# Will this change to a Trainium2 kernel pass its check?

The kernel runs 3 model parts in a row (aimv2, helium, llama1b) on the 8 cores of one Trainium2 chip. It is written with Tile and Bass and kept as a source tree under src/, which a build step joins into one file. The check builds it, runs it in the instruction-level simulator with the race detector on, and compares the outputs with a reference. The source before the change passes.

## The change

~~~diff
--- a/src/schedule.py
+++ b/src/schedule.py
@@ -103,20 +103,21 @@
         *front(0)[1:], (a_fold.run, a, 2), (a_fold.send, a, 2), (act, a, t0), *rotate(0), (turn, a, t3), (warm, 2, 1),
         (scores, b, 0, 0), (scores, b, 0, 1), (warm, 2, 2), (weights, b, 0, 0), (warm, 2, 1), (weights, b, 0, 1), (turn, a, t0), (warm, 2, 2), *mix(0),
         (down, a, t3), (a_down.send, a, t3), *front(1), (warm, 2, 2),
-        (h_project.run, b, 0), (l_enter.pick, b, c), (l_enter.send, c), (down, a, t0), (a_down.send, a, t0),
+        (h_project.run, b, 0), (l_enter.pick, b, c), (l_enter.send, c),
         (a_fold.run, a, t3), (a_fold.send, a, t3), *rotate(1), keys[0], (scores, b, 1, 0), (scores, b, 1, 1), keys[1],
-        (a_fold.rows, a, 1), (a_fold.rows, a, 2), (warm, 2, 2),
+        (a_fold.rows, a, 1), (a_fold.rows, a, 2),
         (l_enter.gain, c), (l_loads.load_cache, c, "v", [c.xg]), (l_loads.load_back, c, [c.xg]), (l_qkv.products, c, 0), (l_enter.sums, c), (l_enter.roots, c), (l_qkv.products, c, 1),
         (l_outputs.send_rows, a, 1, 2), (l_outputs.send_y1, b, 0),
         (weights, b, 1, 0), (weights, b, 1, 1), (l_qkv.tables, c), (l_qkv.rotate, c), *mix(1), *keys[2:], (a_fold.rows, a, 3),
         (l_outputs.store_y0, a, 1, 2), (l_outputs.store_y1, b, 0),
-        (l_scores.spread, c), *front(2)[:4], (l_scores.scores, c), *front(2)[4:], (a_fold.run, a, t0), (a_fold.rows, a, t0),
-        (l_scores.weights, c), (l_outputs.send_rows, a, 3, 0), (warm, 4, 3),
+        (l_scores.spread, c), *front(2)[:4], (l_scores.scores, c), *front(2)[4:], (l_scores.weights, c), (down, a, t0), (a_down.send, a, t0),
+        (l_outputs.send_rows, a, 3), (warm, 4, 1),
         (h_norm.tables, b, 2), (h_qkv.swap, b, 2), (h_qkv.values, b, 2), (l_mix.turn, c), (h_qkv.rotate, b, 2), (h_project.own_columns, a, b, 2),
-        (warm, 4, 2), (l_mix.values, c), (l_mix.lift, c), (l_mix.send, c), (l_outputs.store_y0, a, 3, 0),
-        (scores, b, 2, 0), (scores, b, 2, 1), (h_project.run, b, 1),
-        (l_outputs.send_y1, b, 1), (weights, b, 2, 0), (weights, b, 2, 1), (warm, 2, 1), *mix(2), (warm, 2, 4),
-        (l_project.run, b, c), (l_project.send, c), (warm, 2, 8), (h_project.run, b, 2), (l_outputs.send_last, b),
-        (l_outputs.store_y1, b, 1), (l_outputs.store_y2, c), (l_outputs.store_last, b),
+        (warm, 4, 2), (l_mix.values, c), (l_mix.lift, c), (l_mix.send, c),
+        (scores, b, 2, 0), (scores, b, 2, 1), (h_project.run, b, 1), (weights, b, 2, 0), (weights, b, 2, 1), (a_fold.run, a, t0), *mix(2),
+        (a_fold.rows, a, t0), (warm, 2, 2),
+        (l_project.run, b, c), (l_project.send, c), (l_outputs.send_y1, b, 1), (l_outputs.send_rows, a, 0),
+        (l_outputs.store_y0, a, 3), (warm, 2, 8), (h_project.run, b, 2), (l_outputs.send_last, b),
+        (l_outputs.store_y2, c), (l_outputs.store_y1, b, 1), (l_outputs.store_y0, a, 0), (l_outputs.store_last, b),
     ]
 
~~~

## Review

The diff moves the fold, rows and output steps of t0 later in the schedule. What does src/schedule.py show about the order list, its helper names and the meaning of a, b, c and t0?

~~~text
$ cat -n src/schedule.py | sed -n '1,80p'
1	from contextlib import ExitStack
2	from src.aimv2 import attention as a_att
3	from src.aimv2 import fold as a_fold
4	from src.aimv2 import loads as a_loads
5	from src.aimv2 import mlp_down as a_down
6	from src.aimv2 import mlp_up as a_up
7	from src.aimv2 import norm as a_norm
8	from src.aimv2 import plan as a_plan
9	from src.aimv2 import project as a_project
10	from src.aimv2 import qkv as a_qkv
11	from src.common import arena, consts, exchange, gains
12	from src.common.core import Core
13	from src.common.play import CUT, play
14	from src.common.warm import warm
15	from src.helium import attention as h_att
16	from src.helium import loads as h_loads
17	from src.helium import norm as h_norm
18	from src.helium import plan as h_plan
19	from src.helium import project as h_project
20	from src.helium import qkv as h_qkv
21	from src.helium import weights as h_weights
22	from src.llama1b import cache as l_cache
23	from src.llama1b import enter as l_enter
24	from src.llama1b import loads as l_loads
25	from src.llama1b import mix as l_mix
26	from src.llama1b import outputs as l_outputs
27	from src.llama1b import plan as l_plan
28	from src.llama1b import project as l_project
29	from src.llama1b import qkv as l_qkv
30	from src.llama1b import scores as l_scores
31	def run(tc, ins, outs):
32	    with ExitStack() as stack:
33	        k = Core(tc, ins, outs, stack)
34	        k.pid = k.nc.gpsimd.partition_id()
35	        a = a_plan.Plan(k.arena)
36	        b = h_plan.Plan(k.arena, a.receive_end)
37	        c = l_plan.Plan(k.arena, b.work_end, b.receive_end)
38	        k.gains = gains.Gains(k.arena, k.consts.end, arena.CONSTS_END)
39	        k.own_slot = (k.pid % 4) * 2
40	        with exchange.opened(tc, a.received + b.received + c.received, 32) as k.exchange, tc.manual_schedule():
41	            play(k, "enter", enter(k, a, b, c))
42	            play(k, "aimv2", aimv2(k, a, b, c))
43	            play(k, "helium", helium(k, a, b, c))
44	def enter(k, a, b, c):
45	    act, dve = k.act, k.dve
46	    return [
47	        (a_loads.load_entry, a),
48	        (consts.first,),
49	        CUT,
50	        (warm, 7, 5), (gains.turn, 7, 1),
51	        CUT,
52	        (a_norm.squares, a, 0, act), (a_norm.squares, a, 1, dve), (a_norm.squares, a, 2, act), (a_norm.squares, a, 3, act),
53	        (a_norm.roots, a, 0, (0,)), (a_norm.scale, a, 0), (a_norm.roots, a, 2, (2, 3)),
54	        (warm, 7, 10), (a_norm.turn, a, 0), (a_norm.copy, a, 0, dve), (warm, 7, 1), (a_norm.turn, a, 1), (a_norm.copy, a, 1, act),
55	        (a_norm.scale, a, 2), (a_qkv.gains, a, dve, range(2)),
56	        (warm, 7, 3), (a_norm.turn, a, 2), (a_norm.copy, a, 2, act), (a_norm.turn, a, 3), (a_norm.copy, a, 3, dve), (warm, 7, 2),
57	        (a_loads.load_rest, a),
58	        (h_loads.load_front, b, 0, []),
59	        (a_qkv.gains, a, act, (2, 3)), (a_qkv.gains, a, dve, range(4, 8)),
60	        (a_qkv.products, a),
61	        (a_qkv.copies, a),
62	        CUT,
63	        (consts.rest,),
64	        CUT,
65	    ]
66	def aimv2(k, a, b, c):
67	    t1, t2, t3, t0 = 1, 2, 3, 0
68	    s, e, w, m, m_send = a_att.scores, a_att.exponents, a_att.weights, a_att.mix, a_att.send
69	    on_dve, on_act = (lambda t: (a_att.copy, a, t, k.dve)), (lambda t: (a_att.copy, a, t, k.act))
70	    o, o_send = a_project.run, a_project.send
71	    gain = lambda lane, w, tiles: (a_up.gains, a, lane, w, tiles)
72	    u, sums, roots, act, turn, down, sq = a_up.products, a_up.sums, a_up.roots, a_up.activate, a_up.turn, a_down.run, a_up.squares
73	    return [
74	        (s, a, t1), (s, a, t2), (s, a, t3), (s, a, t0), (e, a, t1), (e, a, t2), (warm, 4, 2), (w, a, t1), (e, a, t3), (warm, 5, 2),
75	        on_dve(t1), (m, a, t1), (m_send, a, t1), (w, a, t2), (warm, 6, 1), on_act(t2), (e, a, t0), (m, a, t2), (m_send, a, t2),
76	        (w, a, t3), (warm, 5, 2), on_dve(t3), (m, a, t3), (m_send, a, t3), (w, a, t0), (warm, 6, 1), on_act(t0),
77	        (warm, 4, 5), (o, a, t1), (o_send, a, t1), gain(k.dve, a.wg, range(3)), (m, a, t0), (m_send, a, t0), (o, a, t2), (o_send, a, t2),
78	        gain(k.dve, a.wg, range(3, 8)), gain(k.act, a.wu, range(2)), (o, a, t3), (o_send, a, t3),
79	        gain(k.dve, a.wu, range(4, 8)), gain(k.act, a.wu, range(2, 4)),
80	        CUT, (gains.turn, 7, 2), CUT, (warm, 4, 3),
~~~

Lines 31 to 80 showed a, b and c as the plans of aimv2, helium and llama1b, and t0 as tile 0. What do lines 80 to 130 show of the order list before the change around the moved steps?

~~~text
$ cat -n src/schedule.py | sed -n '80,130p'
80	        CUT, (gains.turn, 7, 2), CUT, (warm, 4, 3),
81	        (sq, a, t1, k.dve), (h_loads.load_front, b, 1, [a.sq[1]]), (h_loads.load_back, b, [a.sq[1]]),
82	        (u, a, t1, 0), (sums, a, t1), (roots, a, t1), (u, a, t1, 1), (act, a, t1), (o, a, t0), (o_send, a, t0),
83	        (sq, a, t2, k.dve), (u, a, t2, 0), (sums, a, t2), (roots, a, t2), (turn, a, t1), (warm, 2, 1),
84	        (down, a, t1), (a_down.send, a, t1), (u, a, t2, 1), (act, a, t2), (sq, a, t3, k.act), (h_weights.add_up, b, (0, 1)),
85	        (u, a, t3, 0), (sums, a, t3), (roots, a, t3), (turn, a, t2), (down, a, t2), (a_down.send, a, t2),
86	        (a_fold.run, a, t1), (a_fold.send, a, t1), (h_weights.add_up, b, range(2, 8)),
87	        (u, a, t3, 1), (sq, a, t0, k.act), (h_weights.angles, b), (act, a, t3), (u, a, t0, 0), (sums, a, t0), (roots, a, t0), (u, a, t0, 1),
88	    ]
89	def helium(k, a, b, c):
90	    u, act, turn, down, sq, sums, roots = a_up.products, a_up.activate, a_up.turn, a_down.run, a_up.squares, a_up.sums, a_up.roots
91	    t0, t3 = 0, 3
92	    def rotate(t):
93	        return [(h_norm.tables, b, t), (h_qkv.swap, b, t), (h_qkv.values, b, t), (h_qkv.rotate, b, t), (h_project.own_columns, a, b, t)]
94	    def mix(t):
95	        return [(h_att.mix, b, t, 0), (h_att.mix, b, t, 1), (h_att.send, b, t)]
96	    def front(t):
97	        return [(h_norm.squares, a, b, t), (h_qkv.products, a, b, t, 0), (h_norm.sums, b, t), (h_norm.roots, b, t),
98	                (h_qkv.products, a, b, t, 1), (h_qkv.rounded, b, t)]
99	    scores, weights = h_att.scores, h_att.weights
100	    keys = l_cache.steps(k, c)
101	    return [
102	        *front(0)[:1], (l_loads.load_cache, c, "k", [b.sq[0]]), (l_loads.load_front, c, [b.sq[0]]),
103	        *front(0)[1:], (a_fold.run, a, 2), (a_fold.send, a, 2), (act, a, t0), *rotate(0), (turn, a, t3), (warm, 2, 1),
104	        (scores, b, 0, 0), (scores, b, 0, 1), (warm, 2, 2), (weights, b, 0, 0), (warm, 2, 1), (weights, b, 0, 1), (turn, a, t0), (warm, 2, 2), *mix(0),
105	        (down, a, t3), (a_down.send, a, t3), *front(1), (warm, 2, 2),
106	        (h_project.run, b, 0), (l_enter.pick, b, c), (l_enter.send, c), (down, a, t0), (a_down.send, a, t0),
107	        (a_fold.run, a, t3), (a_fold.send, a, t3), *rotate(1), keys[0], (scores, b, 1, 0), (scores, b, 1, 1), keys[1],
108	        (a_fold.rows, a, 1), (a_fold.rows, a, 2), (warm, 2, 2),
109	        (l_enter.gain, c), (l_loads.load_cache, c, "v", [c.xg]), (l_loads.load_back, c, [c.xg]), (l_qkv.products, c, 0), (l_enter.sums, c), (l_enter.roots, c), (l_qkv.products, c, 1),
110	        (l_outputs.send_rows, a, 1, 2), (l_outputs.send_y1, b, 0),
111	        (weights, b, 1, 0), (weights, b, 1, 1), (l_qkv.tables, c), (l_qkv.rotate, c), *mix(1), *keys[2:], (a_fold.rows, a, 3),
112	        (l_outputs.store_y0, a, 1, 2), (l_outputs.store_y1, b, 0),
113	        (l_scores.spread, c), *front(2)[:4], (l_scores.scores, c), *front(2)[4:], (a_fold.run, a, t0), (a_fold.rows, a, t0),
114	        (l_scores.weights, c), (l_outputs.send_rows, a, 3, 0), (warm, 4, 3),
115	        (h_norm.tables, b, 2), (h_qkv.swap, b, 2), (h_qkv.values, b, 2), (l_mix.turn, c), (h_qkv.rotate, b, 2), (h_project.own_columns, a, b, 2),
116	        (warm, 4, 2), (l_mix.values, c), (l_mix.lift, c), (l_mix.send, c), (l_outputs.store_y0, a, 3, 0),
117	        (scores, b, 2, 0), (scores, b, 2, 1), (h_project.run, b, 1),
118	        (l_outputs.send_y1, b, 1), (weights, b, 2, 0), (weights, b, 2, 1), (warm, 2, 1), *mix(2), (warm, 2, 4),
119	        (l_project.run, b, c), (l_project.send, c), (warm, 2, 8), (h_project.run, b, 2), (l_outputs.send_last, b),
120	        (l_outputs.store_y1, b, 1), (l_outputs.store_y2, c), (l_outputs.store_last, b),
121	    ]
~~~

Lines 101 to 121 showed the old order: down and its send for t0 ran before fold t3, fold t0 ran before l_scores.weights, and one send_rows step named tiles 3 and 0. What does src/aimv2/mlp_down.py show of the tiles, banks and semaphores that down and send use?

~~~text
$ cat -n src/aimv2/mlp_down.py | sed -n '1,70p'
1	from src.aimv2.config import HID
2	from src.common import matmul
3	from src.common.types import P
4	BANKS = (2, 3)
5	def run(k, p, t):
6	    nc = k.nc
7	    k.pe.wait(p.at["turned", t])
8	    for g, (lane, copy) in enumerate(((k.act, nc.scalar.copy), (k.dve, nc.vector.tensor_copy))):
9	        bank = k.bank[BANKS[g]]
10	        k.take(k.pe, BANKS[g])
11	        for i in range(4):
12	            c = (4 * g + i) * P
13	            pairs = [(p.wd[0:w, j, c : c + P], p.hidT[t][0:w, j, :]) for j, (_, w) in enumerate(HID)]
14	            inst = matmul.accumulate(nc, bank[:, i * P : (i + 1) * P], pairs)
15	        n = k.pe.add(inst)
16	        lane.wait(n)
17	        n = lane.add(copy(p.dns[t][:, 4 * g : 4 * g + 4, :], bank[:].rearrange("p (i c) -> p i c", i=4)))
18	        k.give(n, BANKS[g])
19	        lane.over(bank, p.dns[t])
20	    k.pe.over(p.wd, p.hidT[t])
21	def send(k, p, t):
22	    k.exchange.scatter(p.dnR[t][:], p.dns[t][:], "R p S c -> S p R c")
~~~

The down code uses banks 2 and 3. The earlier lines did not show what take and give do. What does src/common/core.py show of them?

~~~text
$ cat -n src/common/core.py | sed -n '1,80p'
1	from src.common.arena import Arena
2	from src.common.consts import Consts
3	from src.common.lanes import Lanes
4	from src.common.stream import Stream
5	class Core(Lanes):
6	    def __init__(self, tc, ins, outs, stack):
7	        super().__init__(tc)
8	        self.nc, self.ins, self.outs = tc.nc, ins, outs
9	        self.arena = Arena(tc.nc, stack)
10	        self.bank = self.arena.bank
11	        self.consts = Consts(self.arena, self.touched)
12	        self.stream = Stream(tc)
13	        self.exchange = None
14	        self.held, self.busy = {}, set()
15	    def take(self, lane, *names):
16	        self.wait_for(lane, *names)
17	        for name in names:
18	            if isinstance(name, int):
19	                assert name not in self.busy, f"bank {name} is still in use"
20	                self.busy.add(name)
21	    def wait_for(self, lane, *names):
22	        assert not self.busy & set(names), f"of banks {names} one is still in use"
23	        lane.wait(*(self.held.get(name) for name in names))
24	    def give(self, mark, *names):
25	        for name in names:
26	            self.held[name] = mark
27	            self.busy.discard(name)
28	        return mark
~~~

The earlier lines did not show where dns and dnR lie. What does src/aimv2/plan.py show of their offsets?

~~~text
$ cat -n src/aimv2/plan.py | sed -n '1,80p'
1	from src.aimv2.config import HIDDEN, KT, TILES, TOKENS
2	from src.common import arena
3	from src.common.places import Places, per
4	from src.common.types import BF16, CORES, F32, P
5	ENTRY = {
6	    **per(TILES, "x", [P, KT * P], BF16),
7	    **per(TILES, "h", [P, KT * P], BF16),
8	    "hT": ([P, KT, TOKENS], BF16),
9	}
10	SQUARES = per(TILES, "sq", [P, KT, P], BF16)
11	WEIGHTS = {
12	    "w1a": ([P, KT // 2, 3, P], BF16),
13	    "w1b": ([P, KT // 2, 3, P], BF16),
14	    "wo": ([P, KT, P], BF16),
15	    "wg": ([P, KT, HIDDEN], BF16),
16	    "wu": ([P, KT, HIDDEN], BF16),
17	    "wd": ([P, 3, KT * P], BF16),
18	}
19	SOFTMAX = {**per(TILES, "P", [P, TOKENS], BF16), **per(TILES, "PT", [P, TILES, P], BF16)}
20	HEADS = {
21	    "qT": ([P, TOKENS], BF16),
22	    "kT": ([P, TOKENS], BF16),
23	    "v": ([P, TILES, P], BF16),
24	}
25	ROWS = {
26	    **per(2, "tanh", [P, HIDDEN], F32),
27	    **per(2, "gate", [P, HIDDEN], F32),
28	    **per(2, "hid", [P, HIDDEN], BF16),
29	}
30	WORK = {
31	    "xs": ([P, TILES, P], BF16),
32	    **per(TILES, "mixs", [P, P], BF16),
33	    **per(TILES, "x1f", [P, P], F32),
34	    **per(TILES, "x1s", [P, P], BF16),
35	    **per(TILES, "ys", [P, P], BF16),
36	    **per(TILES, "yn", [P, P], BF16),
37	    **per(TILES // 2, "ssq", [P, 2], F32),
38	    **per(TILES // 2, "r", [P, 2], F32),
39	    **per(TILES, "nmax", [P, 1], F32),
40	    **per(TILES, "rsum", [P, 1], F32),
41	    **per(TILES, "rinv", [P, 1], F32),
42	    **per(TILES, "mean", [P, 1], F32),
43	    **per(TILES, "rh", [P, 1], F32),
44	    **per(TILES, "c", [P, 1], F32),
45	}
46	DOWN = {**per(TILES, "dns", [P, KT, P], BF16), **per(TILES, "hidT", [P, 3, P], BF16)}
47	RECEIVE = {
48	    **per(TILES, "mixR", [P, CORES, P], BF16),
49	    **per(TILES, "x1R", [P, CORES, P], BF16),
50	    **per(TILES, "dnR", [P, CORES, P], BF16),
51	    **per(TILES - 1, "zR", [P, CORES, P], BF16),
52	    **per(TILES, "yN", [P, CORES, P], BF16),
53	}
54	class Plan(Places):
55	    def __init__(self, arena_):
56	        super().__init__(arena_, "a_")
57	        self.at = {}
58	        self.lay(ENTRY, arena.ENTRY, arena.ENTRY_END)
59	        self.lay(SQUARES, arena.ENTRY_KEYS, arena.ENTRY_END)
60	        self.lay(WEIGHTS, arena.WEIGHTS1, arena.WEIGHTS1_END)
61	        self.lay(SOFTMAX, arena.SOFTMAX1, arena.HEADS1)
62	        self.lay(HEADS, arena.HEADS1, arena.HIDDEN1)
63	        self.lay(WORK, self.lay(ROWS, arena.HIDDEN1, arena.WORK3), arena.WORK3)
64	        self.lay(DOWN, arena.WORK3, arena.WORK3_END)
65	        self.receive_end = self.receive(RECEIVE, arena.RECEIVE, arena.RECEIVE_END)
~~~

core.py lines 15 to 28 showed that take waits only for the mark of the last give on a bank, and plan.py lines 30 to 64 put x1f, ys and yn in WORK and dns and hidT in DOWN. What does src/common/arena.py show of the zone offsets, overlaps and the bank list?

~~~text
$ cat -n src/common/arena.py | sed -n '1,80p'
1	from src.common.types import BF16, F32, P
2	SLAB = 206 * 1024
3	BANKS = 8
4	K = 1024
5	ENTRY, ENTRY_KEYS, ENTRY_END = 0, 16 * K, 24 * K
6	WEIGHTS1, WEIGHTS1_END = 24 * K, 49 * K
7	WORK1, WORK1_END = 49 * K, 88 * K
8	SOFTMAX1 = WORK1
9	HEADS1 = WORK1 + 8 * K
10	HIDDEN1 = WORK1 + 12 * K
11	WORK3, WORK3_END = WORK1_END - 11 * K, WORK1_END
12	WEIGHTS2, WEIGHTS2_END = 88 * K, 112 * K
13	TWIN2, TWIN2_END = WEIGHTS2 + 8 * K, WEIGHTS2 + 16 * K
14	WORK2, WORK2_END = 112 * K, 132 * K
15	CONSTS, CONSTS_END = 132 * K, 136 * K
16	RECEIVE, RECEIVE_END = 136 * K, 206 * K
17	assert RECEIVE_END <= SLAB
18	class Arena:
19	    def __init__(self, nc, stack):
20	        self.nc = nc
21	        self.slab = stack.enter_context(nc.sbuf_tensor("slab", [P, SLAB // 2], BF16))
22	        self.base = nc.sbuf_base - SLAB
23	        self.bank = [stack.enter_context(nc.psum_tensor(f"bank{i}", [P, 512], F32)) for i in range(BANKS)]
24	        self.used = {}
25	    def place(self, name, shape, dtype, at, end=SLAB):
26	        size = 2 if dtype == BF16 else 4
27	        for n in shape[1:]:
28	            size *= n
29	        assert at % 64 == 0 and at + size <= end, (name, at, size, end)
30	        tensor = self.nc.alloc_sbuf_tensor_at(name, list(shape), dtype, offset=self.base + at)
31	        self.used[name] = (at, at + size)
32	        return tensor, -(-(at + size) // 64) * 64
33	    def lay(self, places, at, end, prefix=""):
34	        out = {}
35	        for name, (shape, dtype) in places.items():
36	            out[name], at = self.place(prefix + name, shape, dtype, at, end)
37	        return out, at
38	def wide(bank):
39	    return bank.bitcast(BF16)
~~~

The earlier lines did not show the llama1b tiles. What does src/llama1b/plan.py show of zones that could lie over the aimv2 tiles wd, hidT, dns, x1f, ys or yn?

~~~text
$ cat -n src/llama1b/plan.py | sed -n '1,80p'
1	from src.common import arena
2	from src.common.places import Places
3	from src.common.types import BF16, CORES, F32, P
4	from src.llama1b.config import COLUMNS, FIRST, HEAD, HEADS, KT, OUT, PAIRS, PAST, ROWS, SEQS, TILES
5	CACHE = {
6	    "kc": ([P, SEQS, TILES, HEAD], BF16),
7	    "vc": ([P, SEQS, TILES, HEAD], BF16),
8	    "keysT": ([P, PAIRS, PAST], BF16),
9	}
10	FRONT_A = {"wqkv0": ([P, FIRST, COLUMNS], BF16)}
11	FRONT_B = {"wqkv1": ([P, KT - FIRST, COLUMNS], BF16)}
12	BACK = {"wo": ([P, KT, OUT], BF16)}
13	EARLY = {"cosn": ([SEQS, 32], BF16), "sinn": ([SEQS, 32], BF16), "xs": ([P, 2, SEQS], BF16)}
14	WORK = {
15	    "cosf": ([SEQS, 2, 32], F32),
16	    "sinf": ([SEQS, 2, 32], F32),
17	    "sq": ([P, KT, SEQS], BF16),
18	    "xg": ([P, KT, SEQS], BF16),
19	    "raw": ([SEQS, COLUMNS], F32),
20	    "turnA": ([SEQS, HEADS + 1, HEAD], F32),
21	    "turnB": ([SEQS, HEADS + 1, HEAD], F32),
22	    "turned": ([SEQS, HEADS + 1, HEAD], BF16),
23	    "spread": ([P, PAIRS * (ROWS + 8)], BF16),
24	    "knew": ([P, SEQS], BF16),
25	    "vnew": ([SEQS, HEAD], BF16),
26	    "weights": ([ROWS, PAST + SEQS], BF16),
27	    "weightsT": ([P, TILES, ROWS], BF16),
28	    "ownT": ([SEQS, ROWS], BF16),
29	    "mixT": ([HEAD, ROWS], BF16),
30	    "mixs": ([P, 2, SEQS], BF16),
31	    "ys": ([SEQS, OUT], BF16),
32	    "mean": ([SEQS, 1], F32),
33	    "r": ([SEQS, 1], F32),
34	    "nmax": ([ROWS, 3], F32),
35	    "rsum": ([ROWS, 3], F32),
36	    "rinv": ([ROWS, 1], F32),
37	}
38	RECEIVE = {"xR": ([P, CORES, 2, SEQS], BF16), "mixR": ([P, CORES, 2, SEQS], BF16), "yN": ([SEQS, CORES, OUT], BF16)}
39	class Plan(Places):
40	    def __init__(self, arena_, work_at, receive_at):
41	        super().__init__(arena_, "l_")
42	        self.at = {}
43	        self.lay(CACHE, arena.ENTRY, arena.ENTRY_END)
44	        self.lay(FRONT_A, arena.TWIN2, arena.TWIN2_END)
45	        self.lay(FRONT_B, arena.WEIGHTS1, arena.WEIGHTS1 + 6 * arena.K)
46	        self.lay(BACK, arena.RECEIVE, arena.RECEIVE + 8 * arena.K)
47	        self.lay(EARLY, work_at, arena.WORK2_END)
48	        self.lay(WORK, arena.WORK3, arena.WORK3_END)
49	        self.receive_end = self.receive(RECEIVE, receive_at, arena.RECEIVE_END)
50	    def w_tile(self, i):
51	        return self.wqkv[0][:, i, :] if i < FIRST else self.wqkv[1][:, i - FIRST, :]
~~~

arena.py line 11 and both plans, line 64 for aimv2 and line 48 for llama1b, showed DOWN and the llama1b WORK in the same WORK3 zone, so llama1b tiles can share bytes with dns[0] and hidT[0], whose last use now comes later. Another open hazard is the state of banks 2 and 3 at the moved steps. What sizes do the config files give for that overlap?

~~~text
$ grep -rnE '^[A-Z_0-9, ]+ = |^P = ' src
src/main.py:2:EIGHT = ("core_a", "core_b", "hbm")
src/aimv2/config.py:1:TOKENS, WIDTH, HEAD, HIDDEN = 512, 1024, 128, 352
src/aimv2/config.py:2:TILES = TOKENS // 128
src/aimv2/config.py:3:ORDER = (1, 2, 3, 0)
src/aimv2/config.py:4:KT = WIDTH // 128
src/aimv2/config.py:5:EPS = 1e-05
src/aimv2/config.py:6:SCALE = 0.088388348
src/aimv2/config.py:7:GAIN_A, GAIN_M = 0, 8
src/aimv2/config.py:8:HID = ((0, 128), (128, 128), (256, 96))
src/aimv2/config.py:9:STAT = 0
src/aimv2/plan.py:5:ENTRY = {
src/aimv2/plan.py:10:SQUARES = per(TILES, "sq", [P, KT, P], BF16)
src/aimv2/plan.py:11:WEIGHTS = {
src/aimv2/plan.py:19:SOFTMAX = {**per(TILES, "P", [P, TOKENS], BF16), **per(TILES, "PT", [P, TILES, P], BF16)}
src/aimv2/plan.py:20:HEADS = {
src/aimv2/plan.py:25:ROWS = {
src/aimv2/plan.py:30:WORK = {
src/aimv2/plan.py:46:DOWN = {**per(TILES, "dns", [P, KT, P], BF16), **per(TILES, "hidT", [P, 3, P], BF16)}
src/aimv2/plan.py:47:RECEIVE = {
src/aimv2/fold.py:4:BANK = (4, 2, 2, 2)
src/aimv2/attention.py:5:TURN = (4, 7)
src/aimv2/attention.py:6:MIX = (5, 6)
src/aimv2/mlp_down.py:4:BANKS = (2, 3)
src/aimv2/mlp_up.py:5:GATE, UP = (6, 4, 6, 4), (7, 5, 7, 5)
src/aimv2/mlp_up.py:6:TURN = (0, 1)
src/aimv2/qkv.py:3:Q, K, V = 4, 5, 6
src/common/arena.py:2:SLAB = 206 * 1024
src/common/arena.py:3:BANKS = 8
src/common/arena.py:4:K = 1024
src/common/arena.py:5:ENTRY, ENTRY_KEYS, ENTRY_END = 0, 16 * K, 24 * K
src/common/arena.py:6:WEIGHTS1, WEIGHTS1_END = 24 * K, 49 * K
src/common/arena.py:7:WORK1, WORK1_END = 49 * K, 88 * K
src/common/arena.py:8:SOFTMAX1 = WORK1
src/common/arena.py:9:HEADS1 = WORK1 + 8 * K
src/common/arena.py:10:HIDDEN1 = WORK1 + 12 * K
src/common/arena.py:11:WORK3, WORK3_END = WORK1_END - 11 * K, WORK1_END
src/common/arena.py:12:WEIGHTS2, WEIGHTS2_END = 88 * K, 112 * K
src/common/arena.py:13:TWIN2, TWIN2_END = WEIGHTS2 + 8 * K, WEIGHTS2 + 16 * K
src/common/arena.py:14:WORK2, WORK2_END = 112 * K, 132 * K
src/common/arena.py:15:CONSTS, CONSTS_END = 132 * K, 136 * K
(111 lines in all)
~~~

The listing stopped at 40 of 111 lines and did not reach the llama1b numbers; it showed aimv2 KT as 8 tiles of 128. What are the values of SEQS, COLUMNS, HEADS, HEAD, ROWS, PAST, TILES and PAIRS in src/llama1b/config.py?

~~~text
$ cat -n src/llama1b/config.py | sed -n '1,40p'
1	SEQS, WIDTH, HEAD, HEADS, PAST = 16, 2048, 64, 4, 512
2	KT = 16
3	FIRST = 10
4	TILES = PAST // 128
5	PAIRS = SEQS // 2
6	COLUMNS = (HEADS + 2) * HEAD
7	ROWS = SEQS * HEADS
8	OUT = 256
9	EPS = 1e-06
10	SCALE = 0.125
11	GAIN = 16
12	STAT = 2
~~~

The sizes alone do not show when bytes are written. What does src/llama1b/scores.py show of the tiles and banks that spread, scores and weights write and release before the moved down step?

~~~text
$ cat -n src/llama1b/scores.py | sed -n '1,80p'
1	from src.common import softmax
2	from src.common.arena import wide
3	from src.common.types import ACT, ALU
4	from src.llama1b.config import HEAD, HEADS, PAIRS, PAST, ROWS, SCALE, SEQS
5	TURN, PASTS, NEW = 3, 2, 3
6	def spread(k, c):
7	    nc, pe, act = k.nc, k.pe, k.act
8	    bank, ident = k.bank[TURN], k.consts.ident
9	    k.take(pe, TURN)
10	    pe.wait(c.at["rotated"])
11	    out = wide(bank)[:, 0 : (HEADS + 1) * SEQS].rearrange("p (h b) -> p h b", h=HEADS + 1)
12	    for h in range(HEADS + 1):
13	        for s in range(2):
14	            inst = nc.tensor.transpose(out[s * HEAD : (s + 1) * HEAD, h, :], c.turned[:, h, :], ident[0:SEQS, 0:SEQS])
15	    n = pe.add(inst)
16	    pe.over(c.turned)
17	    act.wait(n)
18	    k.take(act, "llama tables")
19	    matrix = c.spread[:].rearrange("p (j c) -> p j c", j=PAIRS)
20	    for s in range(2):
21	        rows = slice(s * HEAD, (s + 1) * HEAD)
22	        src = out[rows, 0:HEADS, s::2].rearrange("p h j -> p j h")
23	        act.add(nc.scalar.activation(matrix[rows, :, 4 * s : 4 * s + HEADS], src, ACT.Copy, scale=SCALE))
24	    c.at["spread"] = k.give(act.add(nc.scalar.copy(c.knew[:], out[:, HEADS, :])), TURN)
25	    act.over(bank, c.spread, c.knew)
26	def scores(k, c):
27	    nc, pe = k.nc, k.pe
28	    past, new, ident = k.bank[PASTS], k.bank[NEW], k.consts.ident
29	    k.take(pe, PASTS, NEW)
30	    pe.wait(c.at["spread"], *(c.at[x] for x in c.at if x[0] == "keys"))
31	    for j in range(PAIRS):
32	        one = dict(start=j == 0, stop=j == PAIRS - 1)
33	        inst = nc.tensor.matmul(past[0:ROWS, :], c.spread[:, j * ROWS : (j + 1) * ROWS], c.keysT[:, j, :], **one)
34	    c.at["scored"] = pe.add(inst)
35	    for j in range(PAIRS):
36	        nc.tensor.matmul(new[0:ROWS, 0:SEQS], c.spread[:, j * ROWS : (j + 1) * ROWS], c.knew[:], start=j == 0, stop=False)
37	    c.at["scored new"] = pe.add(nc.tensor.matmul(new[0:ROWS, 0:SEQS], ident[0:ROWS, 0:ROWS], k.consts.own_key[:], start=False, stop=True))
38	    pe.over(c.spread, c.knew, c.keysT, past, new)
39	def weights(k, c):
40	    nc, act, dve = k.nc, k.act, k.dve
41	    past, new = k.bank[PASTS], k.bank[NEW]
42	    dve.wait(c.at["scored"])
43	    dve.add(softmax.negated_max(nc, c.nmax[:, 0:1], past[0:ROWS, :]))
44	    dve.wait(c.at["scored new"])
45	    n = dve.add(softmax.negated_max(nc, c.nmax[:, 1:2], new[0:ROWS, 0:SEQS]))
46	    dve.wait(n)
47	    n = dve.add(nc.vector.tensor_tensor(c.nmax[:, 2:3], c.nmax[:, 0:1], c.nmax[:, 1:2], ALU.min))
48	    act.wait(n)
49	    act.add(softmax.exponents(nc, c.weights[:, 0:PAST], past[0:ROWS, :], c.nmax[:, 2:3], c.rsum[:, 0:1]))
50	    n = act.add(softmax.exponents(nc, c.weights[:, PAST:], new[0:ROWS, 0:SEQS], c.nmax[:, 2:3], c.rsum[:, 1:2]))
51	    k.give(n, PASTS, NEW)
52	    act.over(past, new, c.nmax)
53	    dve.wait(n)
54	    n = dve.add(nc.vector.tensor_tensor(c.rsum[:, 2:3], c.rsum[:, 0:1], c.rsum[:, 1:2], ALU.add))
55	    dve.wait(n)
56	    c.at["weighed"] = softmax.divide(k, c.weights[:], c.rsum[:, 2:3], c.rinv[:])
57	    dve.over(c.weights, c.rsum, c.rinv)
~~~

With the sizes of src/llama1b/config.py and plan.py, offsets in WORK3 are: c.weights 7616 to 8672 (512+16 columns of 2 bytes), hidT[0] 8192 to 8960 (4 times 2048, plus 768). By this layout 8192 to 8672 are shared, and the changed order puts l_scores.weights before down t0. Whether divide writes c.weights on DVE after the exponent mark is not yet shown. What do the lines of src/common/softmax.py show about divide, its lane and the tile that it writes?

~~~text
$ grep -rnE . src/common/softmax.py
1:from src.common.types import ACT, ALU, X
2:def negated_max(nc, out, scores):
3:    return nc.vector.tensor_reduce(out, scores, axis=X, op=ALU.max, negate=True)
4:def exponents(nc, out, scores, negated, total):
5:    return nc.scalar.activation(out, scores, ACT.Exp, bias=negated, scale=1.0, accum_out=total)
6:def divide(k, p, total, inverse):
7:    n = k.dve.add(k.nc.vector.reciprocal(inverse, total))
8:    k.dve.wait(n)
9:    return k.dve.add(k.nc.vector.tensor_scalar(p, p, inverse, None, ALU.mult))
~~~

Divide at softmax.py line 9 rewrites c.weights on DVE. The old order read hidT[0] before l_scores.weights; the new one reads it after, at shared bytes 8192 to 8672. Does the check report a bad read, or likely a data race with divide?

## Verdict

1. The change moves a_down.run for t0 from line 106 of src/schedule.py to behind l_scores.weights.
2. arena.py line 11, aimv2 plan.py line 64 and llama1b plan.py line 48 put DOWN and the llama1b WORK at the same start, WORK3. hidT[0] spans bytes 8192 to 8960 (4 * 2048, plus 768). c.weights spans 7616 to 8672 (528 * 2 bytes), so 8192 to 8672 are shared.
3. Before, down t0 had read hidT[0] (mlp_down.py lines 13 to 14) ahead of every llama1b step on line 113. Now scores.py lines 49 to 50 write c.weights first, on 64 rows, over the value of hidT[0].
4. Nothing restores it: the turn of t0 stays at line 104. PE takes banks 2 and 3, given at scores.py line 51 after the exponents, so its first product reads bytes 8192 to 8448 that c.weights now owns.
5. softmax.py line 9 also rewrites c.weights on DVE with no mark that down awaits, a possible data race. It follows a sum and a reciprocal, so the PE read likely comes first.
6. Bank use: scores gives 2 and 3 before down takes them, so that assertion likely holds. The moved fold and the send and store queues remain open, weighed as less likely to matter.
7. The read of foreign bytes weighs most: bad read.

Forecast: bad read.

## The check

~~~text
tile_stack_aimv2_helium_llama1b.py: 44 modules, 1506 lines
E   concourse.bass_interp.WorkerFailure: Worker process crashed during simulation: 1 (exit code 1), 2 (exit code 1), 3 (exit code 1), 4 (exit code 1), 5 (exit code 1), 6 (exit code 1), 7 (exit code 1), 8 (exit code 1)
E   Worker 1 raised RuntimeError: Attempt to read data for sbuf tensor timed_kernel/a_hidT0_199 (id: 110) accessed memory that's potentially conflicting with
E     - timed_kernel/l_weights_308 (debug: Some(OpDebugInfo(OpDebugInfoData { op_name: None, tensorizer_id: None, filename: Some("tile_stack_aimv2_helium_llama1b.py"), lineno: Some(45), bass_funcname: Some("common_arena__Arena.place"), kernel_name: Some("test_tile_stack_aimv2_helium_llama1b:timed_kernel"), 
E    [len(self.mem_ids) = 234]
E   caused by RuntimeError: in instruction I-1993: OpDebugInfo(OpDebugInfoData { op_name: None, tensorizer_id: None, filename: Some("tile_stack_aimv2_helium_llama1b.py"), lineno: Some(260), bass_funcname: Some("common_matmul__accumulate"), kernel_name: Some("test_tile_stack_aimv2_helium_llama1b:timed_kernel"), 
E   (The other workers' errors are in this exception's `raised`, and on stderr.)
1 failed
~~~

## Finding the cause

The run failed at a read of a_hidT0 that found bytes last written through l_weights, in accumulate. A cure can give hidT[0] bytes that the llama1b WORK leaves free. Which lines over src/ use hidT or dns, so that its place may change safely?

~~~text
$ grep -rnE 'hidT|dns\b|\bDOWN\b' src
src/aimv2/plan.py:46:DOWN = {**per(TILES, "dns", [P, KT, P], BF16), **per(TILES, "hidT", [P, 3, P], BF16)}
src/aimv2/plan.py:64:        self.lay(DOWN, arena.WORK3, arena.WORK3_END)
src/aimv2/mlp_down.py:13:            pairs = [(p.wd[0:w, j, c : c + P], p.hidT[t][0:w, j, :]) for j, (_, w) in enumerate(HID)]
src/aimv2/mlp_down.py:17:        n = lane.add(copy(p.dns[t][:, 4 * g : 4 * g + 4, :], bank[:].rearrange("p (i c) -> p i c", i=4)))
src/aimv2/mlp_down.py:19:        lane.over(bank, p.dns[t])
src/aimv2/mlp_down.py:20:    k.pe.over(p.wd, p.hidT[t])
src/aimv2/mlp_down.py:22:    k.exchange.scatter(p.dnR[t][:], p.dns[t][:], "R p S c -> S p R c")
src/aimv2/mlp_up.py:82:    k.act.add(nc.scalar.copy(p.hidT[t][:, 0:2, :], out[:, 0:2, :]))
src/aimv2/mlp_up.py:83:    p.at["turned", t] = k.give(k.act.add(nc.scalar.copy(p.hidT[t][0:96, 2, :], out[0:96, 2, :])), TURN[i])
src/aimv2/mlp_up.py:84:    k.act.over(bank, p.hidT[t])
~~~

dns[0], at bytes 0 to 2048 of WORK3, is also written later in the changed order, over cosf, sinf, sq, xg and raw. Which lines over src/ read or write those llama1b tiles, and does any run after the moved down step?

~~~text
$ grep -rnE 'c\.(cosf|sinf|sq|xg|raw)\b' src
src/schedule.py:109:        (l_enter.gain, c), (l_loads.load_cache, c, "v", [c.xg]), (l_loads.load_back, c, [c.xg]), (l_qkv.products, c, 0), (l_enter.sums, c), (l_enter.roots, c), (l_qkv.products, c, 1),
src/llama1b/enter.py:21:    c.at["gained"] = k.dve.add(k.nc.vector.tensor_tensor(c.xg[:], x, columns, ALU.mult))
src/llama1b/enter.py:22:    k.dve.over(c.xg)
src/llama1b/enter.py:23:    c.at["squared"] = k.dve.add(k.nc.vector.tensor_tensor(c.sq[:], x, x, ALU.mult))
src/llama1b/enter.py:24:    k.dve.over(c.xR, c.sq)
src/llama1b/enter.py:29:    c.at["summed"] = k.pe.add(matmul.accumulate(k.nc, bank[0:SEQS, 0:1], [(c.sq[:, i, :], column) for i in range(KT)]))
src/llama1b/enter.py:30:    k.pe.over(c.sq, bank)
src/llama1b/qkv.py:9:        pool.add(g.tensor_copy(c.cosf[:, i, :], c.cosn[:]))
src/llama1b/qkv.py:10:        pool.add(g.tensor_scalar(c.sinf[:, i, :], c.sinn[:], sign, None, ALU.mult))
src/llama1b/qkv.py:12:    pool.over(c.cosn, c.sinn, c.cosf, c.sinf, c.spread)
src/llama1b/qkv.py:19:    pairs = [(c.xg[:, i, :], c.w_tile(i)) for i in tiles]
src/llama1b/qkv.py:21:    k.pe.over(c.xg, *c.wqkv, bank)
src/llama1b/qkv.py:24:        c.at["raw"] = k.give(k.act.add(nc.scalar.activation(c.raw[:], bank[0:SEQS, 0:COLUMNS], ACT.Copy, scale=c.r[:])), BANK)
src/llama1b/qkv.py:25:        k.act.over(bank, c.r, c.raw)
src/llama1b/qkv.py:28:    heads = c.raw[:, 0 : N * HEAD].rearrange("b (h s e) -> b h s e", h=N, s=2)
src/llama1b/qkv.py:29:    cos = c.cosf[:].unsqueeze(1).to_broadcast([SEQS, N, 2, 32])
src/llama1b/qkv.py:35:        sin = c.sinf[:, s, :].unsqueeze(1).to_broadcast([SEQS, N, 32])
src/llama1b/qkv.py:37:    c.at["vnew"] = dve.add(nc.vector.tensor_copy(c.vnew[:], c.raw[:, N * HEAD :]))
src/llama1b/qkv.py:38:    dve.over(c.raw, c.cosf, c.sinf, c.vnew)
~~~

Bank order at the moved fold and rows steps of t0 was left open, as both use bank 4. Which lines over src/helium take, give or hold banks?

~~~text
$ grep -rnE 'k\.(take|give)\(|^(BANK|BANKS|TURN|MIX|[A-Z, ]+) = [0-9(]' src/helium
src/helium/norm.py:4:BANK = (0, 1)
src/helium/norm.py:7:    k.take(k.dve, ("sq", t % 2))
src/helium/norm.py:13:    k.take(k.pe, number)
src/helium/norm.py:16:    b.at["summed", t] = k.give(n, ("sq", t % 2))
src/helium/norm.py:21:    n = k.give(k.dve.add(norms.add_eps(nc.vector, b.mean[t][:], bank[:, 0:1], EPS)), BANK[t % 2])
src/helium/norm.py:33:    k.take(k.pe, number)
src/helium/norm.py:42:    b.at["tabled", t] = k.give(n, number)
src/helium/config.py:1:TOKENS, HEAD, HEADS = 384, 128, 2
src/helium/config.py:3:KT = 8
src/helium/config.py:4:OUT = 256
src/helium/config.py:6:COLUMNS = 512
src/helium/config.py:7:EPS = 1e-06
src/helium/config.py:8:SCALE = 0.088388348
src/helium/config.py:9:GAIN = 0
src/helium/config.py:10:STAT = 1
src/helium/project.py:4:BANK = (2, 5, 4)
src/helium/project.py:11:    k.take(k.pe, number)
src/helium/project.py:19:    b.at["projected", t] = k.give(k.act.add(nc.scalar.copy(b.ys[t][:], out)), number)
src/helium/attention.py:5:SCORES, TURN = ((4, 5), (4, 5), (6, 7)), (0, 1)
src/helium/attention.py:11:    k.take(k.pe, number)
src/helium/attention.py:18:    k.take(k.act, ("P", slot(t, h)))
src/helium/attention.py:21:    k.give(n, number)
src/helium/attention.py:29:    k.take(k.pe, number)
src/helium/attention.py:33:    k.give(n, ("P", slot(t, h)))
src/helium/attention.py:35:    k.take(k.dve, ("PT", slot(t, h)))
src/helium/attention.py:37:    b.at["copied", i] = k.give(k.dve.add(nc.vector.tensor_copy(turned[:, 0 : t + 1, :], out)), number)
src/helium/attention.py:42:    k.take(k.pe, number)
src/helium/attention.py:45:    k.give(n, ("PT", slot(t, h)))
src/helium/attention.py:48:    k.give(k.act.add(nc.scalar.copy(b.mixs[t][:, h, :], bank[:, 0:P])), number)
src/helium/weights.py:6:        k.take(k.act, "gains2")
src/helium/qkv.py:4:RAW, SWAPPED = (4, 4, 6), (5, 5, 7)
src/helium/qkv.py:13:        k.take(k.pe, number)
src/helium/qkv.py:23:    k.take(k.act, ("qkb", t % 2))
src/helium/qkv.py:29:    k.take(k.pe, number)
src/helium/qkv.py:32:    b.at["swapped", t] = k.give(n, ("qkb", t % 2))
src/helium/qkv.py:42:    k.take(k.dve, "turned")
src/helium/qkv.py:45:    k.give(n, RAW[t])
src/helium/qkv.py:49:    k.give(n, SWAPPED[t])
src/helium/qkv.py:53:    b.at["rotated", t] = k.give(n, "turned")
~~~

The full list of read conflicts may name more than one tensor. Which lines of check.log name tensors that conflict?

~~~text
$ grep -rnE 'raised RuntimeError|^E? *- timed_kernel' check.log
190:E   Worker 1 raised RuntimeError: Attempt to read data for sbuf tensor timed_kernel/a_hidT0_199 (id: 110) accessed memory that's potentially conflicting with
191:E     - timed_kernel/l_weights_308 (debug: Some(OpDebugInfo(OpDebugInfoData { op_name: None, tensorizer_id: None, filename: Some("tile_stack_aimv2_helium_llama1b.py"), lineno: Some(45), bass_funcname: Some("common_arena__Arena.place"), kernel_name: Some("test_tile_stack_aimv2_heli
~~~

hidT and dns are declared in plan.py and used by tile index in mlp_up.py and mlp_down.py, and none of the listed users of cosf, sinf, sq, xg and raw lies in scores.py or mix.py; check.log repeats l_weights as the conflict, and the bank grep covered helium alone. Does a place for hidT[0] beyond the llama1b WORK tiles cure the read?

The message names a read of a_hidT0 that finds bytes written through l_weights, in accumulate, which mlp_down.py line 14 calls. plan.py lines 46 and 64 lay hidT[0] at bytes 8192 to 8960 of WORK3; the llama1b WORK starts at WORK3 too, and c.weights lies at 7616 to 8672. The change moved down of t0 behind l_scores.weights, whose exponents (scores.py lines 49 and 50) fill c.weights first, while hidT[0] was filled at line 104 of schedule.py. The last tile of the llama1b WORK, rinv, ends at 10308, and the fourth hidT place spans 10496 to 11264. Reversing the list gives t0 that free place; t3 gets 8192, and its down on line 105 comes before the llama1b WORK writes from line 109 on.

~~~diff
--- a/src/aimv2/plan.py
+++ b/src/aimv2/plan.py
@@ -62,5 +62,6 @@
         self.lay(HEADS, arena.HEADS1, arena.HIDDEN1)
         self.lay(WORK, self.lay(ROWS, arena.HIDDEN1, arena.WORK3), arena.WORK3)
         self.lay(DOWN, arena.WORK3, arena.WORK3_END)
+        self.hidT.reverse()
         self.receive_end = self.receive(RECEIVE, arena.RECEIVE, arena.RECEIVE_END)
 
~~~

The check likely passes: down for t0 reads its own bytes, dns[0] covers llama1b tiles that the listed readers have finished with, and the delayed order stays. What is left open is the bank and queue order around the moved fold and output steps.

~~~text
tile_stack_aimv2_helium_llama1b.py: 44 modules, 1507 lines
Relative error of output 0 in the simulator: 4.038e-03
Relative error of output 1 in the simulator: 6.257e-03
Relative error of output 2 in the simulator: 7.531e-03
1 passed
~~~

## Why

In src/aimv2/plan.py, DOWN starts at WORK3, where src/llama1b/plan.py also starts its WORK. There hidT[0] took bytes 8192 to 8960 and c.weights 7616 to 8672. The change in src/schedule.py put down of t0 behind l_scores.weights, which writes c.weights, while turn of t0, which fills hidT[0], stayed earlier. The changed kernel's run stopped at a read of a_hidT0 conflicting with l_weights. With hidT reversed, so that t0 uses bytes 10496 to 11264, past rinv's end at 10308, the run passed with the delayed order kept. The runs do not isolate whether the exponents or the divide wrote the shared bytes last.

In these versions, down of t0 held when it read hidT[0] before c.weights was written on shared bytes, or from bytes outside c.weights, and failed when it read shared bytes after that write.

Read before the verdict: src/schedule.py:1-80, src/schedule.py:80-130, src/aimv2/mlp_down.py:1-70, src/common/core.py:1-80, src/aimv2/plan.py:1-80, src/common/arena.py:1-80, src/llama1b/plan.py:1-80, src/llama1b/config.py:1-40, src/llama1b/scores.py:1-80.
